# Will this change to a Trainium2 kernel pass its check?

The kernel runs 3 model parts in a row (nomic, lumina, bloom560) on the 8 cores of one Trainium2 chip. It is written with Tile and Bass and kept as a source tree under src/, which a build step joins into one file. The check builds it, runs it in the instruction-level simulator with the race detector on, and compares the outputs with a reference. The source before the change passes.

## The change

~~~diff
--- a/src/common/norm.py
+++ b/src/common/norm.py
@@ -1,4 +1,4 @@
-from src.common.names import ADD, EXP, LN, MUL, POW, SQUARE
+from src.common.names import ADD, EXP, IDENT, LN, MUL, POW, SQUARE
 class Norm:
     def __init__(self, k, x, c, sq, ln, r, nb, width, group, eps, banks):
         self.k, self.x, self.c, self.sq, self.ln, self.r = k, x, c, sq, ln, r
@@ -29,6 +29,19 @@
         self.deviations(ready)
         for b in range(0, self.nb, self.group):
             self.squares_of(b)
+    def apply(self, ready, gain, bias, out):
+        k, half, done = self.k, self.nb // 2, {}
+        k.act.wait(self.summed)
+        for b0 in (0, half):
+            c = self.c[:, b0 : b0 + half, :]
+            t = k.dve.do([ready], k.nc.vector.tensor_tensor, c, c, self.r.unsqueeze(1).to_broadcast([128, half, self.width]), MUL)
+            for b in range(b0, b0 + half):
+                scale, shift = gain[:, b : b + 1], bias[:, b : b + 1]
+                if b == b0:
+                    done[b] = k.act.do([t], k.nc.scalar.activation, out[:, b, :], self.c[:, b, :], IDENT, scale=scale, bias=shift)
+                else:
+                    done[b] = k.dve.do([t, self.summed], k.nc.vector.tensor_scalar, out[:, b, :], self.c[:, b, :], scale, shift, MUL, ADD)
+        return done
     def rstd_by_pool(self):
         k = self.k
         moved = k.free[self.banks[1]] = k.dve.do([self.squares], k.nc.vector.tensor_scalar, self.ln, self.var, 1.0 / (self.nb * 128), self.eps, MUL, ADD)
--- a/src/lumina/oproj.py
+++ b/src/lumina/oproj.py
@@ -36,8 +36,12 @@
             w.release(done)
         if o:
             norm.add(o - 1, xb[:, o - 1, :], cast)
-        ready = k.free[b] = dve.do([done], nc.vector.scalar_tensor_tensor, x[:, o, :], k.bank(b)[:, 0:OWN], gate[:, o : o + 1], xT[:, o % 6, :], MUL, ADD)
-        cast = act.do([ready], nc.scalar.copy, xb[:, o, :], x[:, o, :])
+        add = lambda out: dve.do([done], nc.vector.scalar_tensor_tensor, out, k.bank(b)[:, 0:OWN], gate[:, o : o + 1], xT[:, o % 6, :], MUL, ADD)
+        if o == KB - 1:
+            cast = add(xb[:, o, :])
+        ready = k.free[b] = add(x[:, o, :])
+        if o < KB - 1:
+            cast = act.do([ready], nc.scalar.copy, xb[:, o, :], x[:, o, :])
     norm.add(KB - 1, xb[:, KB - 1, :], cast)
     norm.center(ready)
     k.act.do([], nc.scalar.copy, k.at("b_x16")[:], x[:, 0:8, 0:16])
--- a/src/nomic/ffn.py
+++ b/src/nomic/ffn.py
@@ -1,5 +1,5 @@
 from src.common.linear import Weights, project
-from src.common.names import ADD, IDENT, MUL
+from src.common.names import ADD
 from src.common.norm import Norm
 from src.common.swiglu import SwiGLU
 from src.lumina import fold
@@ -11,6 +11,7 @@
     ffn = SwiGLU(k, "n", xb, k.t["n_xb"], Weights(k, "n_gate", 3, 2, 1024), Weights(k, "n_up", 3, 2, 1024), KB, FB, OWN, GROUP)
     for f in range(0, FB, GROUP):
         ffn.step(f)
+    nc.scalar.preload_act_table_set(k.EXP_LN)
     act.wait(pe.now)
     fold.take(k)
     w = Weights(k, "n_down", 3, 8, 256)
@@ -28,15 +29,14 @@
         if o:
             norm.add(o - 1, xb[:, o - 1, :], cast)
         fold.fold(k, o)
-        ready = k.free[b] = dve.do([done], nc.vector.scalar_tensor_tensor, x[:, o, :], k.bank(b)[:, 0:OWN], bias[:, o : o + 1], x[:, o, :], ADD, ADD)
-        cast = act.do([ready], nc.scalar.copy, xb[:, o, :], x[:, o, :])
+        add = lambda out: dve.do([done, k.t["n_res"]], nc.vector.scalar_tensor_tensor, out, k.bank(b)[:, 0:OWN], bias[:, o : o + 1], x[:, o, :], ADD, ADD)
+        if o == KB - 1:
+            cast = add(xb[:, o, :])
+        ready = k.free[b] = add(x[:, o, :])
+        if o < KB - 1:
+            cast = act.do([ready], nc.scalar.copy, xb[:, o, :], x[:, o, :])
     norm.add(KB - 1, xb[:, KB - 1, :], cast)
     norm.center(ready)
     fold.bias(k, 0)
-    dve.wait(norm.rstd())
-    y0T, gain, bias = k.at("n_y0T"), k.vec("nomic_g_m"), k.vec("nomic_b_m")
-    k.t["n_y0T"] = {}
-    for b in range(KB):
-        scaled = dve.tick(nc.vector.scalar_tensor_tensor(x[:, b, :], norm.c[:, b, :], gain[:, b : b + 1], norm.r, MUL, MUL))
-        k.t["n_y0T"][b] = act.do([scaled], nc.scalar.activation, y0T[:, b, :], x[:, b, :], IDENT, bias=bias[:, b : b + 1])
+    k.t["n_y0T"] = norm.apply(norm.rstd(), k.vec("nomic_g_m"), k.vec("nomic_b_m"), k.at("n_y0T"))
 
--- a/src/nomic/oproj.py
+++ b/src/nomic/oproj.py
@@ -1,5 +1,5 @@
 from src.common.linear import Weights, project
-from src.common.names import ADD, IDENT, MUL
+from src.common.names import ADD, MUL
 from src.common.norm import Norm
 from src.common.warm import warm
 from src.nomic.config import EPS, KB, OWN
@@ -19,16 +19,16 @@
             w.release(done)
         if o:
             norm.add(o - 1, xb[:, o - 1, :], cast)
+        if o == KB - 1:
+            cast = dve.do([done], nc.vector.tensor_tensor, xb[:, o, :], k.bank(b)[:, 0:OWN], ownT[:, o, :], ADD)
         ready = k.free[b] = dve.do([done], nc.vector.tensor_tensor, x[:, o, :], k.bank(b)[:, 0:OWN], ownT[:, o, :], ADD)
-        cast = act.do([ready], nc.scalar.copy, xb[:, o, :], x[:, o, :])
+        if o < KB - 1:
+            cast = act.do([ready], nc.scalar.copy, xb[:, o, :], x[:, o, :])
     norm.add(KB - 1, xb[:, KB - 1, :], cast)
     norm.center(ready)
     warm(k, 7, 4)
-    dve.wait(norm.rstd())
-    act.wait(norm.summed)
-    gain, bias = k.vec("nomic_g_a"), k.vec("nomic_b_a")
-    k.t["n_xb"] = {}
+    gain = k.vec("nomic_g_a")
+    k.t["n_xb"] = norm.apply(norm.rstd(), gain, k.vec("nomic_b_a"), xb)
     for b in range(KB):
-        scaled = dve.tick(nc.vector.scalar_tensor_tensor(x[:, b, :], norm.c[:, b, :], gain[:, b : b + 1], norm.r, MUL, MUL))
-        k.t["n_xb"][b] = act.do([scaled], nc.scalar.activation, xb[:, b, :], x[:, b, :], IDENT, bias=bias[:, b : b + 1])
+        k.t["n_res"] = k.pool.do([*k.t["n_xb"].values()], nc.gpsimd.tensor_scalar, x[:, b, :], norm.c[:, b, :], gain[:, b : b + 1], None, MUL)
 
--- a/src/schedule.py
+++ b/src/schedule.py
@@ -35,18 +35,18 @@
         mod.product(k, 5)
     ex.send("mod", k.at("l_own")[:])
     with section(k, "nomic_tail"):
+        k.nc.scalar.preload_act_table_set(k.EXP_LN)
         heads.clear_max(k)
         l_inputs.tables(k)
         warm(k, 7, 2)
         oproj.run(k)
         ffn.run(k)
-        k.nc.scalar.preload_act_table_set(k.EXP_LN)
         z.run(k)
     ex.send("z", k.at("l_z")[:].rearrange("p b c -> p (b c)"))
     with section(k, "nomic_rows"):
         fold.split_bias(k)
         output.run(k)
-        warm(k, 5, 4)
+        warm(k, 5, 12)
     store_own_y0(k)
 def lumina(k, ex):
     with section(k, "lumina_qkv"):
~~~

## Review

The change moves the norm's final scaling into a new Norm.apply split over two engines, adds a Pool residual, and relocates an activation table preload. This read asks how Norm orders its tiles c, sq, ln and r, and what its waits are.

~~~text
$ cat -n src/common/norm.py | sed -n '1,80p'
1	from src.common.names import ADD, EXP, LN, MUL, POW, SQUARE
2	class Norm:
3	    def __init__(self, k, x, c, sq, ln, r, nb, width, group, eps, banks):
4	        self.k, self.x, self.c, self.sq, self.ln, self.r = k, x, c, sq, ln, r
5	        self.nb, self.width, self.group, self.eps = nb, width, group, eps
6	        self.banks = banks
7	        self.sum, self.var = (k.bank(b)[:, 0:width] for b in banks)
8	    def add(self, b, xb, ticket):
9	        k = self.k
10	        k.pe.wait(ticket, k.free[self.banks[0]] if b == 0 else None)
11	        inst = k.nc.tensor.matmul(self.sum, k.ones, xb, start=b == 0, stop=b == self.nb - 1)
12	        self.summed = k.pe.tick(inst)
13	    def deviations(self, ready):
14	        k, n, g = self.k, self.nb * 128, self.group
15	        k.dve.wait(ready, self.summed)
16	        self.centered, self.squared = {}, {}
17	        for b in range(0, self.nb, g):
18	            mean = self.sum.unsqueeze(1).to_broadcast([128, g, self.width])
19	            self.centered[b] = k.dve.tick(k.nc.vector.scalar_tensor_tensor(self.c[:, b : b + g, :], mean, -1.0 / n, self.x[:, b : b + g, :], MUL, ADD))
20	            self.squared[b] = k.act.do([self.centered[b]], k.nc.scalar.activation, self.sq[:, b : b + g, :], self.c[:, b : b + g, :], SQUARE)
21	        k.free[self.banks[0]] = self.centered[b]
22	    def squares_of(self, b):
23	        k = self.k
24	        k.pe.wait(self.squared[b], k.free[self.banks[1]] if b == 0 else None)
25	        for i in range(b, b + self.group):
26	            inst = k.nc.tensor.matmul(self.var, k.ones, self.sq[:, i, :], start=i == 0, stop=i == self.nb - 1)
27	        self.squares = k.pe.tick(inst)
28	    def center(self, ready):
29	        self.deviations(ready)
30	        for b in range(0, self.nb, self.group):
31	            self.squares_of(b)
32	    def rstd_by_pool(self):
33	        k = self.k
34	        moved = k.free[self.banks[1]] = k.dve.do([self.squares], k.nc.vector.tensor_scalar, self.ln, self.var, 1.0 / (self.nb * 128), self.eps, MUL, ADD)
35	        return k.pool.do([moved, k.pool.now], k.nc.gpsimd.tensor_tensor, self.r, self.ln, k.at("eps")[:, 2:3].to_broadcast([128, self.width]), POW)
36	    def rstd(self):
37	        k = self.k
38	        k.act.wait(self.squares)
39	        done = k.act.tick(k.nc.scalar.activation(self.ln, self.var, LN, scale=1.0 / (self.nb * 128), bias=k.eps[self.eps]))
40	        k.free[self.banks[1]] = done
41	        k.act.wait(done)
42	        return k.act.tick(k.nc.scalar.activation(self.r, self.ln, EXP, scale=-0.5))
~~~

Norm's lines 8 to 42 show rstd waiting on squares, and squares on squared, so the in-place scaling of c follows the Square reads; k.act orders are not yet seen. Hazards to open: mixed-engine tickets in n_xb and n_y0T, c read and x written late by Pool, and table loads. Who uses those tickets, Norm objects and tiles?

~~~text
$ grep -rnE 'n_xb|n_y0T|n_res|Norm\(|nomic_g_|nomic_b_|preload_act_table|EXP_LN' src
src/bloom/norm.py:7:    n = Norm(k, x, k.at("b_c"), k.at("b_sq"), k.at("b_ln")[:], k.at("b_r")[:], KB, 16, KB, EPS, (1, 2))
src/schedule.py:43:        k.nc.scalar.preload_act_table_set(k.EXP_LN)
src/schedule.py:72:        k.nc.scalar.preload_act_table_set(k.EXP_TANH)
src/common/core.py:7:    EXP_LN, EXP_TANH = "natural_log_exp_and_others", "exp_and_others"
src/common/consts.py:4:    ("lumina_cond", 12), ("nomic_g_a", 6), ("nomic_b_a", 6), ("nomic_g_m", 6), ("nomic_b_m", 6), ("lumina_b_mod", 9),
src/nomic/output.py:5:    y0T, y0 = k.at("n_y0T"), k.at("n_y0")
src/nomic/output.py:9:        pe.wait(k.t["n_y0T"][KB - 1], k.free[b])
src/nomic/plan.py:13:        attn["n_pT0"].at, ("n_res", (128, KB, OWN), F32), ("n_ln", (128, OWN), F32), ("n_r", (128, OWN), F32), ("n_y0T", (128, KB, OWN), BF),
src/nomic/plan.py:14:        ("n_c", (128, KB, OWN), F32), ("n_sq", (128, KB, OWN), BF), ("n_xb", (128, KB, OWN), BF),
src/nomic/ffn.py:10:    x, xb = k.at("n_res"), k.at("n_xb")
src/nomic/ffn.py:11:    ffn = SwiGLU(k, "n", xb, k.t["n_xb"], Weights(k, "n_gate", 3, 2, 1024), Weights(k, "n_up", 3, 2, 1024), KB, FB, OWN, GROUP)
src/nomic/ffn.py:17:    bias = k.vec("nomic_b_a")
src/nomic/ffn.py:18:    norm = Norm(k, x, k.at("n_c"), k.at("n_sq"), k.at("n_ln")[:], k.at("n_r")[:], KB, OWN, 2, EPS, (2, 3))
src/nomic/ffn.py:37:    y0T, gain, bias = k.at("n_y0T"), k.vec("nomic_g_m"), k.vec("nomic_b_m")
src/nomic/ffn.py:38:    k.t["n_y0T"] = {}
src/nomic/ffn.py:41:        k.t["n_y0T"][b] = act.do([scaled], nc.scalar.activation, y0T[:, b, :], x[:, b, :], IDENT, bias=bias[:, b : b + 1])
src/nomic/oproj.py:8:    recv, ownT, x, xb = k.at("n_recv"), k.at("n_ownT"), k.at("n_res"), k.at("n_xb")
src/nomic/oproj.py:11:    norm = Norm(k, x, k.at("n_c"), k.at("n_sq"), k.at("n_ln")[:], k.at("n_r")[:], KB, OWN, 2, EPS, (2, 3))
src/nomic/oproj.py:29:    gain, bias = k.vec("nomic_g_a"), k.vec("nomic_b_a")
src/nomic/oproj.py:30:    k.t["n_xb"] = {}
src/nomic/oproj.py:33:        k.t["n_xb"][b] = act.do([scaled], nc.scalar.activation, xb[:, b, :], x[:, b, :], IDENT, bias=bias[:, b : b + 1])
src/lumina/mod.py:4:    nc.scalar.preload_act_table_set(k.EXP_TANH)
src/lumina/oproj.py:27:    norm = Norm(k, x, k.at("l_c"), k.at("l_sq"), k.at("l_ln")[:], k.at("l_r")[:], KB, OWN, 3, EPS, (6, 7))
src/lumina/z.py:8:    y0T, xT = view(k.at("n_y0T")[:])[:, :, :, 0:64], k.at("l_xT")
src/lumina/z.py:9:    norm = Norm(k, xT, k.at("l_c6"), k.at("l_sq6"), k.at("l_ln")[:], k.at("l_r")[:], 6, OWN, 3, EPS, (0, 1))
src/lumina/z.py:11:        norm.add(b, y0T[:, b], k.t["n_y0T"][b])
src/lumina/z.py:13:            done = dve.do([k.t["n_y0T"][b]], nc.vector.tensor_copy, view(xT[:, b - 2 : b + 1, :]), y0T[:, b - 2 : b + 1])
~~~

oproj.py and ffn.py share n_res, n_c and n_xb. The grep points to z.py line 13, a three-block copy of y0T on one ticket, and output.py line 9, waiting on the last block's ticket. Which waits does z.py put before line 13's read of y0T blocks 0 and 3?

~~~text
$ cat -n src/lumina/z.py | sed -n '1,50p'
1	from src.common.names import MUL
2	from src.common.norm import Norm
3	from src.lumina import fold
4	from src.lumina.config import EPS, OWN
5	def run(k):
6	    nc, dve = k.nc, k.dve
7	    view = lambda ap: ap.rearrange("p b (h j) -> p b h j", h=2)
8	    y0T, xT = view(k.at("n_y0T")[:])[:, :, :, 0:64], k.at("l_xT")
9	    norm = Norm(k, xT, k.at("l_c6"), k.at("l_sq6"), k.at("l_ln")[:], k.at("l_r")[:], 6, OWN, 3, EPS, (0, 1))
10	    for b in range(6):
11	        norm.add(b, y0T[:, b], k.t["n_y0T"][b])
12	        if b % 3 == 2:
13	            done = dve.do([k.t["n_y0T"][b]], nc.vector.tensor_copy, view(xT[:, b - 2 : b + 1, :]), y0T[:, b - 2 : b + 1])
14	    norm.center(done)
15	    fold.bias(k, 1)
16	    dve.wait(norm.rstd())
17	    for b in (0, 3):
18	        dve.tick(nc.vector.tensor_tensor(k.at("l_z")[:, b : b + 3, :], norm.c[:, b : b + 3, :], norm.r.unsqueeze(1).to_broadcast([128, 3, OWN]), MUL))
~~~

The tickets' meaning depends on the wrappers behind k.act, k.dve, k.pe and k.pool, which are not yet read. This read asks where core.py takes do, tick, wait and now from.

~~~text
$ cat -n src/common/core.py | sed -n '1,80p'
1	from src.common import consts
2	from src.common.arena import Arena
3	from src.common.lanes import Lane
4	from src.common.plan import KEPT, ONCE, SLOTS
5	from src.common.stream import Stream
6	class Core:
7	    EXP_LN, EXP_TANH = "natural_log_exp_and_others", "exp_and_others"
8	    def __init__(self, tc, ins, outs, base, plan):
9	        nc = tc.nc
10	        self.tc, self.nc, self.ins, self.outs = tc, nc, ins, outs
11	        self.marks, self.section = {}, None
12	        self.pe, self.act, self.dve, self.pool, self.sp = (
13	            Lane(tc, e, n) for e, n in ((nc.tensor, "pe"), (nc.scalar, "act"), (nc.vector, "dve"), (nc.gpsimd, "pool"), (nc.sync, "sp"))
14	        )
15	        self.arena = Arena(nc, base, plan)
16	        self.at, self.bank, self.free = self.arena.at, self.arena.bank, self.arena.bank_free
17	        self.stream = Stream(self, SLOTS, KEPT, ONCE)
18	        self.t = {}
19	    @property
20	    def ident(self):
21	        return self.at("ident")[:]
22	    @property
23	    def ones(self):
24	        return self.at("ones")[:]
25	    @property
26	    def eps(self):
27	        return {e: self.at("eps")[:, i : i + 1] for i, e in enumerate((1e-5, 1e-6))}
28	    def vec(self, name):
29	        return consts.vec(self, name)
~~~

The change moves the EXP_LN preload and lengthens a warm call in schedule.py. This read asks in what order the sections run around lines 20 to 80.

~~~text
$ cat -n src/schedule.py | sed -n '1,80p'
1	from src.bloom import attend as b_attend
2	from src.bloom import cache, final, setup
3	from src.bloom import ffn as b_ffn
4	from src.common import consts, heads
5	from src.common.arena import SLAB
6	from src.common.core import Core
7	from src.common.exchange import Exchange
8	from src.common.names import BF
9	from src.common.plan import BEHIND_H2, BEHIND_KEYS, BEHIND_SCORES, loads, whole
10	from src.common.section import section
11	from src.common.warm import warm
12	from src.lumina import attend as l_attend
13	from src.lumina import ffn as l_ffn
14	from src.lumina import fold, mod, z
15	from src.lumina import inputs as l_inputs
16	from src.lumina import oproj as l_oproj
17	from src.lumina import qkv as l_qkv
18	from src.lumina.config import PARTS
19	from src.nomic import attend, ffn, inputs, oproj, output, qkv
20	def nomic(k, ex):
21	    with section(k, "nomic_attention"):
22	        inputs.load_weights(k)
23	        inputs.load(k)
24	        consts.fill(k)
25	        consts.load(k)
26	        heads.fill(k)
27	        fold.fill(k)
28	        k.stream.feed()
29	        l_inputs.load(k)
30	        warm(k, 7, 10)
31	        qkv.run(k, lambda: mod.silu(k, 6), lambda: consts.table(k, 4))
32	        attend.run(k)
33	    ex.send("n_mix", k.at("n_send")[:])
34	    with section(k, "modulation"):
35	        mod.product(k, 5)
36	    ex.send("mod", k.at("l_own")[:])
37	    with section(k, "nomic_tail"):
38	        heads.clear_max(k)
39	        l_inputs.tables(k)
40	        warm(k, 7, 2)
41	        oproj.run(k)
42	        ffn.run(k)
43	        k.nc.scalar.preload_act_table_set(k.EXP_LN)
44	        z.run(k)
45	    ex.send("z", k.at("l_z")[:].rearrange("p b c -> p (b c)"))
46	    with section(k, "nomic_rows"):
47	        fold.split_bias(k)
48	        output.run(k)
49	        warm(k, 5, 4)
50	    store_own_y0(k)
51	def lumina(k, ex):
52	    with section(k, "lumina_qkv"):
53	        l_qkv.run(k, lambda: k.stream.go("b_qk", k.pe.now))
54	    ex.send_to_first("y0", k.at("n_y0")[:].rearrange("p h c -> p (h c)"), lambda: store_y0(k, ex))
55	    ex.next_group()
56	    with section(k, "lumina_attention"):
57	        setup.load(k)
58	        setup.constants(k)
59	        cache.load_keys(k)
60	        l_attend.run(k)
61	    ex.send("l_mix", k.at("l_mix")[:])
62	    with section(k, "lumina_oproj"):
63	        setup.run(k, 1)
64	        l_oproj.run(k)
65	    for q in range(len(PARTS)):
66	        with section(k, f"lumina_h{q}"):
67	            l_oproj.part(k, q)
68	        if q < 2:
69	            send_h(k, ex, q)
70	    ex.send("x16", k.at("b_x16")[:].rearrange("p b t -> p (b t)"))
71	    with section(k, "bloom_keys"):
72	        k.nc.scalar.preload_act_table_set(k.EXP_TANH)
73	        cache.keys(k, range(8, 16), 2, act_only=True)
74	        k.stream.open(BEHIND_KEYS, k.pe.now)
75	        warm(k, 4, 4)
76	def send_h(k, ex, q):
77	    ex.send(f"h2_{q}", k.at(f"l_h{q}")[:].rearrange("p b j -> p (b j)"))
78	def after(n, side):
79	    for _ in range(n):
80	        yield
~~~

z.py line 13 makes DVE copy blocks b-2 to b on the ticket of block b alone; with apply, blocks 0 and 3 come from ACT and 2 and 5 from DVE, so the ACT writes may lose their wait. Core.py names Lane in lanes.py. What do wait, do, tick and now add as semaphore orders?

~~~text
$ cat -n src/common/lanes.py | sed -n '1,80p'
1	class Lane:
2	    def __init__(self, tc, engine, name):
3	        self.engine, self.name = engine, name
4	        self.sem, self.count, self.seen = tc.alloc_semaphore(name), 0, {}
5	    def tick(self, inst):
6	        inst.then_inc(self.sem, 1)
7	        self.count += 1
8	        return self, self.count
9	    def wait(self, *tickets):
10	        for ticket in tickets:
11	            source, count = ticket or (self, 0)
12	            if self.seen.get(source.name, 0) < count:
13	                self.engine.wait_ge(source.sem, count)
14	                self.seen[source.name] = count
15	    def do(self, tickets, call, *args, **kw):
16	        self.wait(*tickets)
17	        return self.tick(call(*args, **kw))
18	    @property
19	    def now(self):
20	        return self, self.count
21	class Load:
22	    def __init__(self, tc, name):
23	        self.sem, self.name, self.count = tc.alloc_semaphore(name), name, 0
24	    def tick(self, inst):
25	        inst.then_inc(self.sem, 16)
26	        self.count += 16
27	        return self, self.count
~~~

Section nomic_tail covers oproj, ffn and z in schedule.py lines 37 to 44, so no section boundary stands between apply and z.py line 13. This read asks what section adds at its two ends.

~~~text
$ cat -n src/common/section.py | sed -n '1,70p'
1	from contextlib import contextmanager
2	class Section:
3	    def __init__(self, k):
4	        self.k, self.done, self.listed, self.counts = k, {}, set(), {}
5	    def mark(self, lane, tensors):
6	        if lane.name not in self.k.marks:
7	            self.k.marks[lane.name] = self.k.tc.alloc_semaphore(f"mark_{lane.name}")
8	        sem = self.k.marks[lane.name]
9	        self.counts[sem] = self.counts.get(sem, 0) + 1
10	        lane.engine.nop().then_inc(sem, 1)
11	        self.done[sem, self.counts[sem]] = [t[:] for t in tensors]
12	        self.listed |= {t.name for t in tensors}
13	    def finish(self, lane, tensors, *tickets):
14	        lane.wait(*tickets)
15	        self.mark(lane, tensors)
16	@contextmanager
17	def section(k, name, by=None):
18	    k.section, lane = s, by = Section(k), by or k.pool
19	    with k.tc.tile_critical(name=name, done=s.done):
20	        yield
21	        lane.wait(k.pe.now, k.act.now, k.dve.now, k.pool.now)
22	        aps = (getattr(x, "bass_ap", None) for inst in k.nc.cur_bb.bb.instructions for x in (*inst.ins, *inst.outs))
23	        used = {ap.tensor.name for ap in aps if ap is not None} - s.listed
24	        s.mark(lane, [t for t in (*k.arena.tensors.values(), *k.arena.psum) if t.name in used])
~~~

n_xb tickets go to SwiGLU in ffn.py line 11, and under apply they come from two engines. This read asks which of them SwiGLU waits on before it reads xb.

~~~text
$ cat -n src/common/swiglu.py | sed -n '1,70p'
1	from src.common.linear import project
2	from src.common.names import ADD, MUL, TANH
3	class SwiGLU:
4	    def __init__(self, k, prefix, x, ready, gate, up, nk, nf, width, group):
5	        self.k, self.x, self.ready, self.gate, self.up = k, x, ready, gate, up
6	        self.nk, self.nf, self.width, self.group = nk, nf, width, group
7	        self.hid = k.at(f"{prefix}_hid")
8	        self.tanh, self.silu = ([k.at(f"{prefix}_{n}{i}") for i in range(2)] for n in ("tanh", "silu"))
9	        self.done, self.tanh_free, self.silu_free = {}, {}, {}
10	    def step(self, f):
11	        k, nc, i = self.k, self.k.nc, f // self.group % 2
12	        g, w = min(self.group, self.nf - f), self.width
13	        ps = [k.bank(b + i)[:, 0 : g * w].rearrange("p (n c) -> p n c", n=g) for b in (4, 6)]
14	        done = []
15	        for j, (weights, bank) in enumerate(((self.gate, 4 + i), (self.up, 6 + i))):
16	            k.pe.wait(k.free[bank])
17	            for n in range(g):
18	                c = (f + n) * 128
19	                if c % weights.cc == 0:
20	                    weights.take()
21	                if f == 0 and n == 0 and j == 0:
22	                    for b in range(self.nk):
23	                        k.pe.wait(self.ready[b])
24	                        inst = nc.tensor.matmul(ps[j][:, n, :], weights.at(b, 0), self.x[:, b, :], start=b == 0, stop=b == self.nk - 1)
25	                else:
26	                    inst = project(k, ps[j][:, n, :], weights, c % weights.cc, lambda b: self.x[:, b, :], self.nk)
27	                if (c + 128) % weights.cc == 0:
28	                    weights.release(k.pe.tick(inst))
29	                    inst = None
30	            done.append(k.pe.tick(inst) if inst is not None else k.pe.now)
31	        tanh, silu = self.tanh[i][:, 0:g, :], self.silu[i][:, 0:g, :]
32	        k.act.wait(done[0], self.tanh_free.get(i))
33	        t = k.act.tick(nc.scalar.activation(tanh, ps[0], TANH, scale=0.5))
34	        k.dve.wait(t)
35	        s = k.dve.tick(nc.vector.scalar_tensor_tensor(silu, tanh, 1.0, ps[0], ADD, MUL))
36	        self.tanh_free[i] = k.free[4 + i] = s
37	        k.dve.wait(s, done[1])
38	        self.done[f] = k.free[6 + i] = k.dve.tick(nc.vector.scalar_tensor_tensor(self.hid[:, f : f + g, :], silu, 0.5, ps[1], MUL, MUL))
~~~

Lane.wait emits a wait for the named source alone, so a DVE ticket does not cover ACT writes that DVE itself has not waited for; SwiGLU lines 22 and 23 wait on every block's ticket; Section waits at its end. Section enters tile_critical at section.py line 19, and no automatic order inside it has been seen. Where does the Tile page state what is ordered inside critical sections?

~~~text
$ grep -rnE 'Critical sections|critical section|inside a section|own semaphores' docs/trainium-docs/programming-models/02-tile.md
(library or docs, not printed)
~~~

The search pointed to line 116 of 02-tile.md for critical sections. This read asks whether Tile orders instructions inside a section or leaves that to the kernel's own semaphores.

~~~text
$ cat -n docs/trainium-docs/programming-models/02-tile.md | sed -n '116,160p'
(library or docs, not printed)
~~~

Critical-section text, 02-tile.md lines 118 to 149, says Tile adds no waits between instructions of a body. The reader at z.py line 13 still waits for one ticket. This search asks for the constants OWN and KB that size the tiles and give the block indices of apply.

~~~text
$ grep -rnE 'OWN|KB|QT|EPS' src/nomic/config.py
8:KB = D // 128
11:QT, KT = 5, 10
13:OWN = 160
14:EPS = 1e-5
~~~

KB and OWN printed D // 128 and 160. D stayed unprinted in config.py, so the block count behind KB - 1 and half is unproved, though z.py loops over six blocks. This search asks for D in the nomic config.

~~~text
$ grep -rnE '^D\b|D =|D,|FB|import' src/nomic/config.py
7:T, D, FF = 1280, 768, 3072
9:FB = FF // 128
~~~

D is 768, so KB is 768 // 128 = 6 and half is 3. The open question is whether the check reports z.py line 13's DVE copy of blocks 0 and 3.

## Verdict

1. Norm.apply now writes y0T blocks 0 and 3 (half = 6 // 2) on ACT and the other four on DVE. Before, ffn.py line 41 wrote all six on ACT.
2. z.py line 13 is unchanged: DVE copies blocks 0 to 2 on n_y0T[2], and 3 to 5 on n_y0T[5]. Formerly those ACT tickets covered the earlier ACT blocks. Now both are DVE tickets, and lanes.py lines 9 to 14 wait only on the source named.
3. apply gives DVE no ACT wait after the ACT writes; z.py line 11 makes only PE wait on them; nomic_tail spans both modules. 02-tile.md says Tile adds no waits between the instructions of a section's body. The ACT writes of blocks 0 and 3 are unordered with the DVE reads: fires.
4. n_xb: swiglu.py lines 22 and 23 wait on every block. output.py line 9 waits on block 5, but PE already waited on all six in z.py. Closed.
5. n_res: Pool waits on all n_xb tickets; the residual adds wait on Pool's last ticket, before DVE rewrites n_c. Closed.
6. Table reload for TANH after the moved preload, and Pool's acceptance of an AP scalar, remain open but likely harmless. The unordered copy weighs most.

Forecast: data race.

## The check

~~~text
tile_stack_nomic_lumina_bloom560.py: 45 modules, 1743 lines
E   concourse.bass_interp.WorkerRaceCondition: Worker process crashed during simulation: 1 (exit code 1), 2 (exit code 1), 3 (exit code 1), 4 (exit code 1), 5 (exit code 1), 6 (exit code 1), 7 (exit code 1), 8 (exit code 1)
E   Worker 1 raised bass_rust.RaceCondition: Serialization hazard (Pool instruction with Q7 core 0 writing SBUF partitions 64-79 then Pool instruction with Q7 core 4 writing SBUF partitions 64-79): the earlier instruction is Pool instruction #33 and engine Pool is only synchronized with Pool instructions through #32 when the current instruction issues; two Q7 cores both reading, or both writing, the same 16 SBUF partitions at the same time can corrupt data and hang the Pool engine (seen on trn2 hardware). Make the Pool engine wait for the earlier instruction's completion before it issues the current one.
E   Earlier instruction:
E   I-1567 :  PL Memset out=[dt.bfloat16@timed_kernel/qT_163_set+196608:[[3072, 1], [1, 3072]]] mode=Const constant=0  update:S[pool]++1 layer=timed_kernel
E   Current instruction:
E   I-1730 :  PL TensorScalarPtr wait:S[dve]>=162 out=[dt.float32@timed_kernel/n_res_1580_set:[[960, 128], [1, 160]]] in=[dt.float32@timed_kernel/n_c_1582_set:[[960, 128], [1, 160]], dt.float32@timed_kernel/table_672_set+12:[[128, 128], [1, 1]]] op0=AluOpType.mult reverse0=False op1=AluOpType.bypass reverse1=False apply_transpose=False is_tensor_scalar_addr=False is_scalar_tensor_tensor=False is_tensor_tensor_scan=False negate_second_output=False  update:S[pool]++1 layer=timed_kernel
E   (The other workers' errors are in this exception's `raised`, and on stderr.)
1 failed
~~~

## Finding the cause

The check reported a race of another kind than the z.py copy: a Pool memset on qT, then the Pool write of n_res, without a wait on Pool's own count. This read asks whether heads.py line 9 is that memset and how its neighbours wait.

~~~text
$ cat -n src/common/heads.py | sed -n '1,12p'
1	def fill(k):
2	    nc, dve, pool = k.nc, k.dve, k.pool
3	    dve.do([], nc.vector.memset, k.at("qT")[64:128, :, :], 0.0)
4	    zeroed = dve.do([], nc.vector.memset, k.at("kT")[64:128, :, :], 0.0)
5	    pool.do([zeroed, pool.now], nc.gpsimd.memset, k.at("kT")[64:65, :, :], 1.0)
6	    k.t["ones"] = pool.do([pool.now], nc.gpsimd.memset, k.at("v")[:, :, :, 64:65], 1.0)
7	    k.t["zeroed"] = zeroed
8	def clear_max(k):
9	    k.t["zeroed"] = k.pool.do([k.pe.now, k.pool.now], k.nc.gpsimd.memset, k.at("qT")[64:65, :, :], 0.0)
10	def transpose(k, rot, both, t, bank, ready):
11	    nc, pe, cols = k.nc, k.pe, slice(t * 128, t * 128 + 128)
12	    ps = k.bank(bank, rot.dtype)[:, 0:384].rearrange("p (h c) -> p h c", h=3)
~~~

The message prints instructions I-1567 and I-1730 of worker 1; its other workers' errors are not in the printed lines. This search asks whether any worker in check.log names another pair, such as the y0T copy.

~~~text
$ grep -rnE 'raised|Earlier instruction|Current instruction|n_y0T|Serialization hazard' check.log
29:bass_rust.RaceCondition: Serialization hazard (Pool instruction with Q7 core 0 writing SBUF partitions 64-79 then Pool instruction with Q7 core 4 writing SBUF partitions 64-79): the earlier instruction is Pool instruction #33 and engine Pool is only synchronized with Pool instructions through #32 when the current in
47:bass_rust.RaceCondition: Serialization hazard (Pool instruction with Q7 core 0 writing SBUF partitions 64-79 then Pool instruction with Q7 core 4 writing SBUF partitions 64-79): the earlier instruction is Pool instruction #33 and engine Pool is only synchronized with Pool instructions through #32 when the current in
65:bass_rust.RaceCondition: Serialization hazard (Pool instruction with Q7 core 0 writing SBUF partitions 64-79 then Pool instruction with Q7 core 4 writing SBUF partitions 64-79): the earlier instruction is Pool instruction #33 and engine Pool is only synchronized with Pool instructions through #32 when the current in
83:bass_rust.RaceCondition: Serialization hazard (Pool instruction with Q7 core 0 writing SBUF partitions 64-79 then Pool instruction with Q7 core 4 writing SBUF partitions 64-79): the earlier instruction is Pool instruction #33 and engine Pool is only synchronized with Pool instructions through #32 when the current in
101:bass_rust.RaceCondition: Serialization hazard (Pool instruction with Q7 core 0 writing SBUF partitions 64-79 then Pool instruction with Q7 core 4 writing SBUF partitions 64-79): the earlier instruction is Pool instruction #33 and engine Pool is only synchronized with Pool instructions through #32 when the current i
119:bass_rust.RaceCondition: Serialization hazard (Pool instruction with Q7 core 0 writing SBUF partitions 64-79 then Pool instruction with Q7 core 4 writing SBUF partitions 64-79): the earlier instruction is Pool instruction #33 and engine Pool is only synchronized with Pool instructions through #32 when the current i
137:bass_rust.RaceCondition: Serialization hazard (Pool instruction with Q7 core 0 writing SBUF partitions 64-79 then Pool instruction with Q7 core 4 writing SBUF partitions 64-79): the earlier instruction is Pool instruction #33 and engine Pool is only synchronized with Pool instructions through #32 when the current i
155:bass_rust.RaceCondition: Serialization hazard (Pool instruction with Q7 core 0 writing SBUF partitions 64-79 then Pool instruction with Q7 core 4 writing SBUF partitions 64-79): the earlier instruction is Pool instruction #33 and engine Pool is only synchronized with Pool instructions through #32 when the current i
174:E   Worker 1 raised bass_rust.RaceCondition: Serialization hazard (Pool instruction with Q7 core 0 writing SBUF partitions 64-79 then Pool instruction with Q7 core 4 writing SBUF partitions 64-79): the earlier instruction is Pool instruction #33 and engine Pool is only synchronized with Pool instructions through #3
175:E   Earlier instruction:
177:E   Current instruction:
[cut]
~~~

The message speaks of Q7 cores 0 and 4 for a one-partition memset and a 128-partition write. This search asks what the docs say about the Q7 cores and their partitions.

~~~text
$ grep -rnE 'Q7 core.*partition|partitions.*Q7 core' docs
(library or docs, not printed)
~~~

heads.py line 9 is the qT memset on partition 64; 01-bass.md line 204 says program order does not order Pool's cores among themselves. Do a Pool wait in oproj.py and the block tickets in z.py line 13 bring a pass?

The message names a Pool memset of qT (I-1567), then the Pool write of n_res (I-1730), by Q7 cores 0 and 4 on partitions 64-79. heads.py line 9, clear_max, issues that memset on partition 64. The change's k.pool.do line in nomic/oproj.py waits only on n_xb tickets (the message prints one wait, dve>=162), so Pool is proved complete only through #32 while the memset is #33; other Pool calls in heads.py pass pool.now. The added line set it off. Not printed, likely next: z.py line 13 has DVE copy three y0T blocks on a DVE ticket although Norm.apply writes blocks 0 and 3 on ACT; the patch gives that copy all three tickets.

~~~diff
--- a/src/lumina/z.py
+++ b/src/lumina/z.py
@@ -10,7 +10,7 @@
     for b in range(6):
         norm.add(b, y0T[:, b], k.t["n_y0T"][b])
         if b % 3 == 2:
-            done = dve.do([k.t["n_y0T"][b]], nc.vector.tensor_copy, view(xT[:, b - 2 : b + 1, :]), y0T[:, b - 2 : b + 1])
+            done = dve.do([k.t["n_y0T"][i] for i in range(b - 2, b + 1)], nc.vector.tensor_copy, view(xT[:, b - 2 : b + 1, :]), y0T[:, b - 2 : b + 1])
     norm.center(done)
     fold.bias(k, 1)
     dve.wait(norm.rstd())
--- a/src/nomic/oproj.py
+++ b/src/nomic/oproj.py
@@ -30,5 +30,5 @@
     gain = k.vec("nomic_g_a")
     k.t["n_xb"] = norm.apply(norm.rstd(), gain, k.vec("nomic_b_a"), xb)
     for b in range(KB):
-        k.t["n_res"] = k.pool.do([*k.t["n_xb"].values()], nc.gpsimd.tensor_scalar, x[:, b, :], norm.c[:, b, :], gain[:, b : b + 1], None, MUL)
+        k.t["n_res"] = k.pool.do([*k.t["n_xb"].values(), k.pool.now], nc.gpsimd.tensor_scalar, x[:, b, :], norm.c[:, b, :], gain[:, b : b + 1], None, MUL)
 
~~~

The check likely passes: the Pool write of n_res waits for the qT memset's increment, and the DVE copy in z.py waits for the ACT writes of y0T blocks 0 and 3. No wait added here likely closes a cycle, since each awaited instruction stands earlier in program order.

~~~text
tile_stack_nomic_lumina_bloom560.py: 45 modules, 1743 lines
Relative error of output 0 in the simulator: 3.199e-03
Relative error of output 1 in the simulator: 3.838e-03
Relative error of output 2 in the simulator: 6.000e-03
1 passed
~~~

The fix was run again with one part left out at a time (lines of the changed kernel):
- src/lumina/z.py:13: needed; without it: E   concourse.bass_interp.WorkerRaceCondition: Worker process crashed during simulation: 1 (exit code 1), 2 (exit code 1), 3 (exit code 1), 4 (exit code 1), 5 (exit code 1), 6 (exit code 1), 7 (exit c
- src/nomic/oproj.py:33: needed; without it: E   concourse.bass_interp.WorkerRaceCondition: Worker process crashed during simulation: 1 (exit code 1), 2 (exit code 1), 3 (exit code 1), 4 (exit code 1), 5 (exit code 1), 6 (exit code 1), 7 (exit c

## Why

In src/nomic/oproj.py the added Pool write of n_res waited only on n_xb tickets, which come from ACT and DVE. The qT memset from clear_max (src/common/heads.py line 9) was Pool instruction #33, while Pool was synchronized only through #32; the printed RaceCondition names this pair. The patch added k.pool.now there and, in src/lumina/z.py line 13, the tickets of all three copied y0T blocks, since Norm.apply writes blocks 0 and 3 on ACT. The patched kernel passed. Leaving out either part brought WorkerRaceCondition, but that text is cut before the accesses, so the runs do not name the z.py pair.

The verdict named the class rightly, but step 5 closed n_res although Pool's wait there left out Pool's own count.

A Pool write behind the qT memset failed where its tickets left out Pool's own count, and held where they included it.

Read before the verdict: src/common/norm.py:1-80, src/lumina/z.py:1-50, src/common/core.py:1-80, src/schedule.py:1-80, src/common/lanes.py:1-80, src/common/section.py:1-70, src/common/swiglu.py:1-70, docs/trainium-docs/programming-models/02-tile.md:116-160.
